# Will this change to a Trainium2 kernel pass its check?

The kernel runs 3 model parts in a row (fnetl, yuan, dsdec) on the 8 cores of one Trainium2 chip. It is written with Tile and Bass and kept as a source tree under src/, which a build step joins into one file. The check builds it, runs it in the instruction-level simulator with the race detector on, and compares the outputs with a reference. The source before the change passes.

## The change

~~~diff
--- a/src/common/places.py
+++ b/src/common/places.py
@@ -1,31 +1,31 @@
 PLACES = {
-    "f_mixed": 0, "d_lat.2": 0, "d_mix": 0, "y_recvb": 0, "d_y": 0, "d_opart": 128, "f_cos_d.3": 2560, "d_yT": 4096,
-    "vec_raw": 6656, "f_cos_t": 6784, "d_ql": 8192, "d_ctx": 8192, "d_pdiag": 8576, "y_cos_rows": 8960,
-    "f_part0": 8960, "f_y": 8960, "y_mixa": 8960, "y_sta": 8960, "d_qn": 8960, "d_krrow": 8960, "d_qr": 9088,
-    "d_krT": 9088, "d_newT": 9152, "f_xT1": 9216, "y_stalla": 9216, "parts_in": 9472, "d_part": 9472, "y_tail": 9472,
-    "vec_rows": 9856, "y_cos_rest": 10368, "f_x.3": 10496, "y_twice": 10496, "y_hsend": 11008, "y_n": 11648,
-    "f_x.1": 12544, "y_rows": 13568, "y_rsend": 13696, "f_xT0": 14592, "d_turn": 15232, "d_rope_vec": 15488,
-    "y_wu.3": 15616, "d_x4": 15616, "d_h4": 17152, "d_hid": 17920, "f_w_up.1": 21120, "f_part1": 21120,
-    "y_wd.1": 21120, "f_n": 25216, "d_wuv": 25216, "y_partb": 25216, "f_hid": 26240, "f_x.0": 27264, "f_cen": 27264,
-    "y_mallb": 27264, "d_wo.1": 27264, "f_sin_d.3": 29312, "d_latT.1": 31360, "d_pT": 31360, "f_b_b": 33408,
-    "d_wu.3": 34688, "y_wq.1": 35456, "y_mixb": 35456, "y_h2a": 35456, "y_stb": 35456, "y_ptb": 36480, "y_pa": 36480,
-    "y_sqb": 37248, "y_pta": 38528, "y_sqa": 38528, "f_recv1": 39552, "d_qrecv": 39552, "d_krraw": 40128,
-    "y_xallb": 40192, "d_pall": 40192, "d_rope_rows": 44800, "f_turned": 45056, "f_res": 46656, "y_sin_rest": 48064,
-    "y_wu.0": 48384, "d_new": 53888, "d_wd.3": 53888, "f_sin_t": 54912, "y_res": 54912, "d_h": 54912, "d_p": 54912,
-    "d_qsend": 56192, "d_rope": 56768, "d_qrp": 57024, "d_pnew": 57216, "d_which": 57408, "y_rot": 57472,
-    "y_mask": 57728, "y_wu.2": 57984, "f_cos_d.1": 63488, "y_stallb": 63488, "y_wd.4": 64512, "f_sin_d.2": 67584,
-    "d_lat.0": 68608, "d_wd.0": 68608, "f_cos_d.0": 71680, "d_wd.1": 72704, "f_g_b": 76800, "y_xalla": 76800,
-    "onesf": 78848, "y_wv.1": 79360, "y_xb": 79360, "d_sq": 80384, "d_gc": 81152, "y_xa": 82176, "d_x": 82432,
-    "ones": 83456, "y_wv.0": 83712, "y_hid": 83712, "d_wd.4": 87552, "f_sin_d.1": 87808, "d_lat.1": 87808,
-    "d_wd.5": 91648, "f_x.4": 91904, "f_x.2": 93952, "y_sin_rows": 96000, "d_ctxall": 96000, "y_wg.0": 96384,
-    "f_all1": 101888, "y_q": 101888, "d_latT.0": 101888, "d_wu.0": 101888, "y_v": 103168, "y_k": 104704,
-    "f_all0": 107008, "d_wd.2": 107392, "y_malla": 110080, "d_latT.2": 110080, "d_wu.2": 111488, "y_hall": 112128,
-    "f_cos_d.2": 117248, "y_cos": 117248, "d_rotn": 118272, "d_wg.2": 118272, "y_wk.1": 121344, "d_wkv": 121344,
-    "d_rotT": 123776, "d_wu.1": 123776, "y_wo.0": 125440, "f_w_up.0": 129536, "y_wd.2": 129920, "y_wu.1": 134016,
-    "y_resin": 139520, "d_wq.1": 139520, "d_wg.0": 139520, "y_wk.0": 140800, "y_sin": 144896, "f_w_down.0": 145536,
-    "y_wd.3": 145664, "y_wg.1": 149760, "ident": 155264, "y_wg.3": 155520, "f_w_down.1": 161024, "y_wd.5": 161024,
-    "vec": 165120, "power": 165312, "vec_blocks": 165376, "y_wg.2": 165568, "y_wo.1": 171072, "d_wo.0": 171072,
-    "f_sin_d.0": 175168, "y_wd.0": 175168, "f_recv0": 179264, "y_h": 179264, "d_wukT": 179264, "d_wg.1": 179264,
-    "d_wq.0": 181312, "y_wq.0": 184512, "d_wg.3": 184768, "f_own": 188608, "d_wuk": 188608,
+    "d_rope": 0, "d_pdiag": 0, "d_mix": 0, "d_h4": 0, "d_part": 0, "y_rot": 256, "d_gc": 256, "vec_raw": 512,
+    "y_cos": 512, "d_x4": 768, "d_rope_vec": 1152, "y_wg.3": 1280, "d_hid": 2304, "y_tail": 2304, "d_y": 2304,
+    "y_rows": 6400, "d_yT": 6400, "f_all0": 6784, "y_hsend": 6784, "y_sta": 6784, "d_sq": 6784, "y_mixa": 7040,
+    "y_sqa": 7296, "d_wuv": 7552, "y_rsend": 9600, "y_wd.3": 9600, "f_cen": 10880, "f_w_up.1": 11904, "y_q": 13696,
+    "y_hid": 13696, "f_y": 14976, "f_sin_d.2": 16000, "f_hid": 16000, "y_res": 17536, "d_h": 17536, "d_wg.2": 17536,
+    "d_qn": 18304, "d_krraw": 18304, "d_krrow": 18368, "d_qr": 18432, "d_wuk": 18816, "y_pa": 18816, "y_stb": 19584,
+    "f_x.3": 20096, "y_pta": 20864, "d_wukT": 20864, "y_sin": 21120, "y_sin_rows": 22144, "d_rope_rows": 22400,
+    "y_mask": 22656, "y_cos_rest": 22912, "y_cos_rows": 23040, "y_xa": 23040, "y_wg.2": 23296, "ident": 28800,
+    "y_wu.1": 29056, "ones": 34560, "f_all1": 34816, "y_n": 34816, "y_mallb": 34816, "d_wo.1": 34816,
+    "y_partb": 34816, "f_part0": 36864, "d_wo.0": 38912, "f_x.4": 39936, "y_twice": 39936, "f_sin_t": 41984,
+    "d_lat.0": 43008, "f_cos_d.1": 43264, "d_wd.1": 44288, "f_mixed": 47360, "y_recvb": 48384, "f_cos_t": 49920,
+    "f_w_up.0": 51200, "y_xallb": 51200, "f_w_down.0": 55296, "d_pall": 57856, "y_wg.0": 59392, "f_cos_d.2": 64896,
+    "y_wd.0": 64896, "y_hall": 68992, "d_wq.1": 68992, "d_wg.0": 68992, "f_xT1": 74112, "d_newT": 74496,
+    "d_opart": 74496, "d_krT": 74560, "y_sin_rest": 74752, "d_turn": 74880, "d_qsend": 75136, "d_ctx": 75264,
+    "vec": 75712, "f_x.0": 75904, "y_stallb": 75904, "y_xb": 76928, "onesf": 77952, "f_w_down.1": 78464, "d_x": 78464,
+    "y_wd.2": 79232, "f_xT0": 82560, "power": 83328, "y_wk.0": 83392, "y_wd.4": 83392, "f_g_b": 87488,
+    "y_wd.1": 87488, "f_res": 89536, "vec_rows": 90944, "d_ctxall": 91584, "y_wu.2": 91968, "f_sin_d.3": 97472,
+    "f_part1": 97472, "parts_in": 97472, "f_x.1": 101568, "d_ql": 103616, "y_stalla": 104384, "y_wg.1": 104640,
+    "d_which": 110144, "y_wu.3": 110208, "y_wu.0": 115712, "f_cos_d.3": 121216, "d_lat.2": 121216, "d_wd.3": 121216,
+    "f_cos_d.0": 125312, "d_wd.0": 125312, "d_pnew": 129408, "f_x.2": 129600, "y_xalla": 129600, "y_wv.1": 131648,
+    "y_ptb": 131648, "y_h2a": 131648, "y_sqb": 131648, "d_rotT": 131648, "d_wu.1": 131648, "y_mixb": 133696,
+    "f_own": 135744, "y_v": 135744, "vec_blocks": 137792, "y_wq.1": 137984, "y_wd.5": 137984, "y_wo.1": 142080,
+    "d_latT.2": 142080, "d_wu.2": 142080, "y_wq.0": 146176, "d_pT": 147584, "d_wd.2": 147584, "d_qrp": 150272,
+    "d_new": 150464, "f_sin_d.1": 151488, "d_lat.1": 151488, "d_wd.5": 151680, "f_n": 155584, "f_sin_d.0": 157632,
+    "d_rotn": 159680, "d_wg.1": 159680, "f_recv1": 162752, "y_h": 162752, "d_wkv": 162752, "d_latT.1": 165184,
+    "d_wu.0": 165184, "y_wo.0": 168000, "d_wu.3": 170688, "f_recv0": 172096, "y_k": 172096, "d_latT.0": 173376,
+    "d_wd.4": 176192, "y_wk.1": 177344, "y_resin": 181440, "d_wq.0": 181568, "d_wg.3": 181568, "y_wv.0": 182720,
+    "f_turned": 186816, "d_qrecv": 187712, "y_malla": 188288, "d_p": 188288, "f_b_b": 188416,
 }
 
--- a/src/common/stream.py
+++ b/src/common/stream.py
@@ -9,10 +9,17 @@
         self.ring = [tc.alloc_semaphore(f"stream_{i}") for i in range(RING)]
     def add(self, name, src, dst=None, clear=None):
         self.queue.append(Load(name, src, dst, clear))
+    def mark(self, name):
+        self.queue.append(name)
     def advance(self, stage):
-        now = -1 if stage is None else self.arena.plan.stages[stage]
-        while self.queue and self.arena.plan.free_after(self.queue[0].name) <= now:
+        self.now = -1 if stage is None else self.arena.plan.stages[stage]
+        while self.queue and not isinstance(self.queue[0], str) and self.arena.plan.free_after(self.queue[0].name) <= self.now:
             self.issue(self.queue.pop(0))
+    def gate(self, name, ap, stage):
+        assert self.queue[0] == name, self.queue[0]
+        self.queue.pop(0)
+        self.nc.sync.keepalive_nop([self.nc.sync.lower_ap(ap)])
+        self.advance(stage)
     def issue(self, load):
         tile = self.arena[load.name]
         sem = self.ring[self.issued % RING]
--- a/src/dsdec/plan.py
+++ b/src/dsdec/plan.py
@@ -25,7 +25,7 @@
     p.add("d_wkv", (P, KT * KVC + P - KVC), "y_attn", "d_q")
     p.add("d_gc", (B, C), "y_attn", "d_kv")
     p.add("d_wo", (P, HEADS, D), "d_in", "d_mix", parts=2)
-    p.add("d_wg", (P, KT, HIDC), "d_kv", "d_gu", parts=4)
+    p.add("d_wg", (P, KT, HIDC), ("d_kv", "d_kv", "d_attn", "d_attn"), "d_gu", parts=4)
     p.add("d_wu", (P, KT, HIDC), "d_ctx", "d_gu", parts=4)
     p.add("d_wd", (P, 6, D), "d_mix", "d_down", parts=6)
     p.add("d_rope", (P, P), "start", "d_kv")
@@ -37,7 +37,7 @@
     p.add("d_h", (P, KT, T), "d_in", "d_kv")
     p.add("d_qn", (P, HEADS, T), "d_q", "d_q")
     p.add("d_qr", (P, T), "d_q", "d_q")
-    p.add("d_qsend", (P, 8, SEND), "start", "d_q")
+    p.add("d_qsend", (P, 8, SEND), "start", "d_attn")
     p.add("d_qrecv", (P, 8, SEND), "y_qkv", "d_attn")
     p.add("d_krrow", (B, ROT), "d_kv", "d_kv")
     p.add("d_newT", (P, CT, B), "d_kv", "d_attn")
@@ -51,14 +51,14 @@
     p.add("d_pdiag", (ROWS, ROWS), "d_ctx", "d_ctx")
     p.add("d_pnew", (P, ROWS), "start", "d_ctx")
     p.add("d_which", (ROWS, B), "start", "d_ctx")
-    p.add("d_ctx", (P, 8, CT * B, 2), "d_ctx", "d_ctx")
+    p.add("d_ctx", (P, 8, CT * B, 2), "d_ctx", "d_gu")
     p.add("d_ctxall", (P, 8, CT * B, 2), "y_qkv", "d_mix")
     p.add("d_mix", (P, HEADS, T), "d_mix", "d_mix")
-    p.add("d_opart", (P, KT, T), "d_mix", "d_mix")
+    p.add("d_opart", (P, KT, T), "d_mix", "d_down")
     p.add("d_x4", (P, KT, T), "d_gu", "d_out", F32)
     p.add("d_h4", (P, KT, T), "d_gu", "d_gu")
     p.add("d_hid", (P, 6, T), "d_gu", "d_down")
-    p.add("d_part", (P, KT, T), "d_down", "d_down")
+    p.add("d_part", (P, KT, T), "d_down", "d_out")
     p.add("d_pall", (P, 8, KT, T), "d_gu", "d_out")
     p.add("d_yT", (P, KT, T), "d_out", "d_out")
     p.add("d_y", (T, D), "d_out", "d_out")
--- a/src/fnetl/plan.py
+++ b/src/fnetl/plan.py
@@ -23,13 +23,13 @@
     p.add("f_n", (ROWS, D), "f_dft", "f_dft")
     p.add("f_res", (P, DT * ROWS + PAD), "start", "f_out")
     for c in range(CHUNKS):
-        p.add(f"f_xT{c}", (P, KC, ROWS), "f_dft", "f_up")
+        p.add(f"f_xT{c}", (P, KC, ROWS), "f_dft", "f_down")
         p.add(f"f_all{c}", (P, 8, KC, ROWS), "f_dft", "f_up")
-        p.add(f"f_part{c}", (P, 8, KC, ROWS), "f_down", "f_down")
+        p.add(f"f_part{c}", (P, 8, KC, ROWS), "f_down", "f_out")
         p.add(f"f_recv{c}", (P, 8 * KC * ROWS + PAD), "start", "f_out")
     p.add("f_hid", (P, HT, T), "f_up", "f_down")
     p.add("f_cen", (ROWS, D), "f_out", "f_out", F32)
-    p.add("f_y", (ROWS, D), "f_out", "f_out")
+    p.add("f_y", (ROWS, D), "f_out", "y_attn")
 def loads(s, ins):
     s.add("f_cos_t", ins["fnetl_cos_t"][:, :])
     s.add("f_sin_t", ins["fnetl_sin_t"][:, :])
@@ -38,13 +38,13 @@
         for name, key in (("f_cos_d", "fnetl_cos_d"), ("f_sin_d", "fnetl_sin_d")):
             s.add(f"{name}.{i}", ins[key].rearrange("(p k) d -> p k d", p=P)[:, 2 * i : 2 * i + 2, :])
     in_parts(s, ins, "f_w_up", "fnetl_w_m0up", DT, 2)
-    in_parts(s, ins, "f_w_down", "fnetl_w_m0down", HT, 2)
 def in_parts(s, ins, name, key, tiles, parts):
     src = ins[key].rearrange("(p k) n -> p k n", p=P)
     per = tiles // parts
     for i in range(parts):
         s.add(f"{name}.{i}", src[:, per * i : per * (i + 1), :])
-def rows(s, ins):
+def late_loads(s, ins):
+    in_parts(s, ins, "f_w_down", "fnetl_w_m0down", HT, 2)
     s.add("f_g_b", ins["fnetl_g_b0"].rearrange("(o d) -> o d", o=1).to_broadcast([ROWS, D]))
     s.add("f_b_b", ins["fnetl_b_b0"].rearrange("(o d) -> o d", o=1).to_broadcast([ROWS, D]))
 
--- a/src/schedule.py
+++ b/src/schedule.py
@@ -26,6 +26,11 @@
     dplan.buffers(p)
     p.place()
     return p
+def gated_waits(s, ex, first, mark, ap, stage):
+    def last():
+        ex.wait(first + CHUNKS - 1)
+        s.gate(mark, ap, stage)
+    return [lambda c=c: ex.wait(first + c) for c in range(CHUNKS - 1)] + [last]
 def fnetl(tc, a, s, pool, ins, y0):
     nc = tc.nc
     outs_of = [a[f"f_all{c}"][:] for c in range(CHUNKS)] + [fmlp.received(a, c) for c in range(CHUNKS)]
@@ -45,7 +50,7 @@
         tables.masks(tc, a)
         dtables.build(tc, a)
         tables.ropes(tc, a)
-        fmlp.up(tc, a, [lambda c=c: ex.wait(c) for c in range(CHUNKS)])
+        fmlp.up(tc, a, gated_waits(s, ex, 0, "x1", a[f"f_all{CHUNKS - 1}"][:], "f_dft"))
         s.advance("f_up")
         for c in range(CHUNKS):
             fmlp.down(tc, a, c)
@@ -54,7 +59,7 @@
         s.advance("f_down")
         for k in range(8):
             qkv.fold(tc, a, "y_wq", k)
-        ffinish.run(tc, a, pool, [lambda c=c: ex.wait(CHUNKS + c) for c in range(CHUNKS)])
+        ffinish.run(tc, a, pool, gated_waits(s, ex, CHUNKS, "parts", fmlp.received(a, CHUNKS - 1), "f_down"))
         enter.scaled(tc, a, pool)
         ex.send(4, a["y_hall"][:], a["y_hsend"][:], GATHER, "R p k t -> S p R k t")
         enter.residual(tc, a)
@@ -65,7 +70,7 @@
         ex.send(6, y0[:, :], a["f_y"][:], GATHER, "R p d -> S (R p) d")
         for i in (4, 5, 6):
             ex.wait(i)
-    s.advance("f_out")
+    s.gate("y0", a["y_hall"][:], "f_out")
 def mlp_pieces(tc, a, ex, pool):
     def project():
         ex.wait(2)
@@ -159,18 +164,26 @@
     s.advance("b_rows")
     ex.wait(2)
     output.final(tc, a, outs[2])
+def load_order(s, ins):
+    fplan.loads(s, ins)
+    yplan.loads(s, ins)
+    s.mark("x1")
+    fplan.late_loads(s, ins)
+    yplan.attention_weights(s, ins)
+    yplan.gate_weights(s, ins)
+    s.mark("parts")
+    yplan.up_weights(s, ins)
+    s.mark("y0")
+    yplan.down_weights(s, ins)
+    dplan.cache_loads(s, ins)
+    dplan.weights(s, ins)
 def program(tc, ins, outs):
     nc = tc.nc
     with tc.tile_pool(name="arena", bufs=1) as sbuf, tc.tile_pool(name="banks", bufs=8, space=bass.MemoryType.PSUM) as psum, tc.tile_pool(name="small", bufs=2) as small, tc.tile_pool(name="work", bufs=1) as work:
         pool = Scratch(small, work)
         a = Arena(tc, make_plan(), sbuf, psum)
         s = Stream(tc, a)
-        fplan.loads(s, ins)
-        fplan.rows(s, ins)
-        yplan.loads(s, ins)
-        yplan.weights(s, ins)
-        dplan.cache_loads(s, ins)
-        dplan.weights(s, ins)
+        load_order(s, ins)
         y0 = nc.dram_tensor("y0_all", [640, 1024], BF16)
         y1 = nc.dram_tensor("y1_all", [8, 128, 3, 256], BF16)[:, :, :, :]
         with tc.manual_schedule(engines=ENGINES):
--- a/src/yuan/plan.py
+++ b/src/yuan/plan.py
@@ -16,7 +16,7 @@
     p.add("y_wo", (P, KT, 256), "start", "y_down", parts=2)
     p.add("y_wg", (P, KT, HIDC), "start", "d_mix", parts=4)
     p.add("y_wu", (P, KT, HIDC), "start", "d_mix", parts=4)
-    p.add("y_wd", (P, 6, D), "f_out", "d_down", parts=6)
+    p.add("y_wd", (P, 6, D), ("y_qkv",) * 3 + ("y_attn",) * 3, "d_down", parts=6)
     for n in ("y_cos", "y_sin"):
         p.add(f"{n}_rows", (P, 2, 64), "start", "f_up")
         p.add(f"{n}_rest", (64, 64), "start", "f_up")
@@ -25,8 +25,8 @@
     p.add("y_rot", (P, P), "start", "y_qkv")
     p.add("y_mask", (P, P), "start", "y_o")
     p.add("y_n", (80, 1024), "f_out", "f_out")
-    p.add("y_hsend", (P, 8, TOK), "f_out", "f_out")
-    p.add("y_rsend", (P, 4, 2, 2, TOK), "f_out", "f_out")
+    p.add("y_hsend", (P, 8, TOK), "f_out", "y_qkv")
+    p.add("y_rsend", (P, 4, 2, 2, TOK), "f_out", "y_qkv")
     p.add("y_hall", (P, 8, 8, TOK), "f_dft", "y_qkv")
     p.add("y_resin", (P, 8, 2, TOK), "f_dft", "y_qkv")
     p.add("y_res", (P, 2, T), "y_qkv", "y_down")
@@ -36,13 +36,13 @@
     p.add("y_v", (P, 3, HEADS * P), "y_qkv", "y_o")
     p.add("y_pta", (P, 3, P), "y_attn", "y_attn")
     p.add("y_ptb", (P, HEADS, 2, 256), "y_attn", "y_o")
-    p.add("y_mixa", (P, HEADS, 64), "y_attn", "y_attn")
-    p.add("y_mixb", (P, HEADS, 256), "y_attn", "y_o")
+    p.add("y_mixa", (P, HEADS, 64), "y_attn", "y_gu")
+    p.add("y_mixb", (P, HEADS, 256), "y_attn", "y_down")
     for g, n in (("a", 64), ("b", 256)):
         stage = {"a": "y_o", "b": "y_down"}[g]
         p.add(f"y_x{g}", (P, 2, n), stage, "b_rows")
         p.add(f"y_sq{g}", (P, 2, n), stage, stage)
-        p.add(f"y_st{g}", (1, n), stage, stage, F32)
+        p.add(f"y_st{g}", (1, n), stage, {"a": "y_down", "b": "d_kv"}[g], F32)
     p.add("y_h2a", (P, 8, 2, 64), "y_gu", "y_gu")
     p.add("y_malla", (P, 8, HEADS, 64), "y_qkv", "y_down")
     p.add("y_mallb", (P, 8, HEADS, 256), "y_qkv", "y_down")
@@ -53,15 +53,15 @@
     p.add("parts_in", (P, 8, KT, NEXT), "y_qkv", "d_gu")
     p.add("y_recvb", (P, 8, 2, BULK), "d_gu", "b_rows")
     p.add("y_hid", (P, 6, T), "y_gu", "d_down")
-    p.add("y_pa", (P, KT, NEXT), "y_down", "y_down")
-    p.add("y_partb", (P, 8, 2, BULK), "d_gu", "b_rows")
+    p.add("y_pa", (P, KT, NEXT), "y_down", "d_q")
+    p.add("y_partb", (P, 8, 2, BULK), "d_gu", "d_out")
     p.add("y_rows", (P, 3, 256), "b_rows", "b_rows")
     p.add("y_tail", (NEXT, D), "b_rows", "b_rows")
 def loads(s, ins):
     for name, key in (("y_cos", "yuan_cos"), ("y_sin", "yuan_sin")):
         s.add(f"{name}_rows", ins[key][:256, :].rearrange("(t p) e -> p t e", p=P))
         s.add(f"{name}_rest", ins[key][256:, :])
-def weights(s, ins):
+def attention_weights(s, ins):
     for w in "qkv":
         src = ins[f"yuan_w_{w}"].rearrange("(h p k) n -> p h k n", h=2, p=P)
         for h in range(2):
@@ -69,7 +69,10 @@
     src = ins["yuan_w_o"].rearrange("(k p) n -> p k n", p=P)
     for h in range(2):
         s.add(f"y_wo.{h}", src[:, 8 * h : 8 * h + 8])
+def gate_weights(s, ins):
     by_block(s, ins, "y_wg", "yuan_w_gate", 2)
+def up_weights(s, ins):
     by_block(s, ins, "y_wu", "yuan_w_up", 2)
+def down_weights(s, ins):
     by_rows(s, ins, "y_wd", "yuan_w_down", 6)
 
~~~

## Review

The diff changes buffer places, stage ranges in the plans, and splits the load stream with marks and gates. The first question is what src/schedule.py shows about the order of stages and exchanges.

~~~text
$ cat -n src/schedule.py | sed -n '1,80p'
1	from concourse import bass
2	from src.common import consts
3	from src.common.arena import Arena, Plan, Scratch
4	from src.common.base import BF16, ENGINES
5	from src.common.exchange import exchange
6	from src.common.ordering import Filler
7	from src.common.softmax import normalized
8	from src.common.stream import Stream
9	from src.dsdec import attend as dattend, cache, newkey, output, query, tables as dtables
10	from src.dsdec import plan as dplan
11	from src.dsdec.config import ROWS, SCALE
12	from src.fnetl import dft, finish as ffinish, mlp as fmlp
13	from src.fnetl import plan as fplan
14	from src.fnetl.config import CHUNKS
15	from src.yuan import attend, enter, finish as yfinish, mlp as ymlp, oproj, qkv, tables
16	from src.yuan import plan as yplan
17	from src.yuan.mlp import SLOTS
18	STAGES = ("start", "f_dft", "f_up", "f_down", "f_out", "y_qkv", "y_attn", "y_o", "y_gu", "y_down",
19	          "d_in", "d_q", "d_kv", "d_attn", "d_ctx", "d_mix", "d_gu", "d_down", "b_rows", "d_out", "end")
20	GATHER, TO_EACH = "repeat", "rearrange"
21	def make_plan():
22	    p = Plan(STAGES)
23	    consts.plan(p, "start", "end")
24	    fplan.buffers(p)
25	    yplan.buffers(p)
26	    dplan.buffers(p)
27	    p.place()
28	    return p
29	def fnetl(tc, a, s, pool, ins, y0):
30	    nc = tc.nc
31	    outs_of = [a[f"f_all{c}"][:] for c in range(CHUNKS)] + [fmlp.received(a, c) for c in range(CHUNKS)]
32	    outs_of += [a["y_hall"][:], a["y_resin"][:], y0[:, :]]
33	    with exchange(tc, outs_of, len(outs_of)) as ex:
34	        dft.turn_tables(nc, a)
35	        dft.mix_positions(nc, a)
36	        halves = dft.mix_features(nc, a)
37	        consts.widen(tc, a)
38	        dft.norm(nc, a, pool, halves)
39	        for c in range(CHUNKS):
40	            dft.turn_norm(nc, a, c)
41	            ex.send(c, a[f"f_all{c}"][:], a[f"f_xT{c}"][:], GATHER, "R p k t -> S p R k t")
42	        dft.residual(nc, a)
43	        s.advance("f_dft")
44	        consts.turn_blocks(tc, a)
45	        tables.masks(tc, a)
46	        dtables.build(tc, a)
47	        tables.ropes(tc, a)
48	        fmlp.up(tc, a, [lambda c=c: ex.wait(c) for c in range(CHUNKS)])
49	        s.advance("f_up")
50	        for c in range(CHUNKS):
51	            fmlp.down(tc, a, c)
52	            flat = a[f"f_part{c}"][:].rearrange("p s k t -> p s (k t)")
53	            ex.send(CHUNKS + c, fmlp.received(a, c), flat, TO_EACH, "R p S x -> S p R x")
54	        s.advance("f_down")
55	        for k in range(8):
56	            qkv.fold(tc, a, "y_wq", k)
57	        ffinish.run(tc, a, pool, [lambda c=c: ex.wait(CHUNKS + c) for c in range(CHUNKS)])
58	        enter.scaled(tc, a, pool)
59	        ex.send(4, a["y_hall"][:], a["y_hsend"][:], GATHER, "R p k t -> S p R k t")
60	        enter.residual(tc, a)
61	        ex.send(5, a["y_resin"][:].rearrange("p r m t -> p r (m t)"), a["y_rsend"][:].rearrange("p s d m t -> p (s d) (m t)"), TO_EACH, "R p S x -> S p R x")
62	        for w in "kv":
63	            for k in range(8):
64	                qkv.fold(tc, a, f"y_w{w}", k)
65	        ex.send(6, y0[:, :], a["f_y"][:], GATHER, "R p d -> S (R p) d")
66	        for i in (4, 5, 6):
67	            ex.wait(i)
68	    s.advance("f_out")
69	def mlp_pieces(tc, a, ex, pool):
70	    def project():
71	        ex.wait(2)
72	        oproj.run(tc, a, "b")
73	        ex.send(3, a["y_xallb"][:], a["y_xb"][:], GATHER, "R p m t -> S p R m t")
74	        ex.send(4, a["y_stallb"][:], a["y_stb"][:], GATHER, "R p t -> S (R p) t")
75	    def scale():
76	        ex.wait(3)
77	        ex.wait(4)
78	        ymlp.scale_input(tc, a, pool, "b")
79	    mlp = [project, scale] + [lambda j=j: ymlp.gate_up_b(tc, a, pool, j) for j in range(6)]
80	    return Filler(mlp + [lambda r=r, m=m: ymlp.down_b(tc, a, r, m) for r, m in SLOTS])
~~~

Lines 29 to 68 show the order: sends 0 and 1 of f_xT, advance f_dft, fmlp.up with the waits, advance f_up, down with its sends, advance f_down, finish, sends 4 to 6 and their waits. How does the rest of schedule.py order sends, waits and advances after f_out?

~~~text
$ cat -n src/schedule.py | sed -n '80,159p'
80	    return Filler(mlp + [lambda r=r, m=m: ymlp.down_b(tc, a, r, m) for r, m in SLOTS])
81	def bulk_rows(tc, a, ex, y1, outs):
82	    part = a["y_partb"][:].rearrange("p s m t -> p s (m t)")
83	    ex.send(0, a["y_recvb"][:].rearrange("p r m t -> p r (m t)"), part, TO_EACH, "R p S x -> S p R x")
84	    yfinish.tail(tc, a, outs[1])
85	    ex.wait(0)
86	    yfinish.rows(tc, a)
87	    ex.send(1, y1.rearrange("r p t c -> r p (t c)"), a["y_rows"][:].rearrange("p t c -> p (t c)"), GATHER, "R p x -> S R p x")
88	    ex.wait(1)
89	    yfinish.store(tc, y1, outs[1])
90	def last_tokens(tc, a, s, ex, pool, cached, mlp):
91	    nc = tc.nc
92	    bulk = attend.Bulk(nc, a, pool)
93	    attention = Filler(bulk.pieces())
94	    bank = attend.last_scores(nc, a)
95	    bulk.scores(0)
96	    attend.last_mix(nc, a, attend.last_weights(nc, a, pool, bank))
97	    ex.send(0, a["y_malla"][:], a["y_mixa"][:], GATHER, "R p m t -> S p R m t")
98	    attention.take(3)
99	    s.advance("y_attn")
100	    ex.wait(0)
101	    oproj.run(tc, a, "a")
102	    ex.send(1, a["y_xalla"][:], a["y_xa"][:], GATHER, "R p m t -> S p R m t")
103	    ex.send(5, a["y_stalla"][:], a["y_sta"][:], GATHER, "R p t -> S (R p) t")
104	    attention.rest()
105	    ex.send(2, a["y_mallb"][:], a["y_mixb"][:], GATHER, "R p m t -> S p R m t")
106	    s.advance("y_o")
107	    ex.wait(1)
108	    ex.wait(5)
109	    ymlp.scale_input(tc, a, pool, "a")
110	    ymlp.gate_up_a(tc, a, pool)
111	    cached.take(2)
112	    s.advance("y_gu")
113	    ymlp.down_a(tc, a)
114	    ex.send(6, a["parts_in"][:], a["y_pa"][:], GATHER, "R p k t -> S p R k t")
115	    mlp.take(1)
116	    cached.take(3)
117	    s.advance("y_down")
118	    ex.wait(6)
119	def dsdec(tc, a, s, ex, pool, cached, mlp):
120	    nc = tc.nc
121	    query.enter(tc, a, pool, lambda: cached.take(4))
122	    s.advance("d_in")
123	    query.run(tc, a, lambda: cached.take(2))
124	    ex.send(7, a["d_qrecv"][:], a["d_qsend"][:], TO_EACH, "R p S x -> S p R x")
125	    cached.rest()
126	    s.advance("d_q")
127	    mlp.take(2)
128	    ex.wait(7)
129	    dattend.gather_queries(nc, a)
130	    newkey.rows(tc, a, pool)
131	    banks = []
132	    for lo in (0, 512):
133	        dattend.scores(nc, a, banks, lo)
134	    newkey.columns(tc, a)
135	    dattend.scores(nc, a, banks, 1024)
136	    s.advance("d_kv")
137	    normalized(nc, pool, banks, ROWS, SCALE)
138	    mlp.take(1)
139	    s.advance("d_attn")
140	    dattend.context(nc, a)
141	    flat = a["d_ctx"][:].rearrange("p s k h -> p s (k h)")
142	    ex.send(8, a["d_ctxall"][:].rearrange("p r k h -> p r (k h)"), flat, TO_EACH, "R p S x -> S p R x")
143	    s.advance("d_ctx")
144	    mlp.take(2)
145	    ex.wait(8)
146	    output.mix(tc, a)
147	    ex.send(9, a["parts_in"][:], a["d_opart"][:], GATHER, "R p k t -> S p R k t")
148	    mlp.take(2)
149	    s.advance("d_mix")
150	    ex.wait(9)
151	def ends(tc, a, s, ex, pool, mlp, y1, outs):
152	    output.gate_up(tc, a, pool, lambda: mlp.take(6), lambda: mlp.take(2))
153	    s.advance("d_gu")
154	    output.down(tc, a)
155	    ex.send(2, a["d_pall"][:], a["d_part"][:], GATHER, "R p k t -> S p R k t")
156	    mlp.rest()
157	    s.advance("d_down")
158	    bulk_rows(tc, a, ex, y1, outs)
159	    s.advance("b_rows")
~~~

The printed part of schedule.py leaves open how the program ends and issues its first loads. Where does the program body first call advance, and how is the queue filled?

~~~text
$ cat -n src/schedule.py | sed -n '159,215p'
159	    s.advance("b_rows")
160	    ex.wait(2)
161	    output.final(tc, a, outs[2])
162	def program(tc, ins, outs):
163	    nc = tc.nc
164	    with tc.tile_pool(name="arena", bufs=1) as sbuf, tc.tile_pool(name="banks", bufs=8, space=bass.MemoryType.PSUM) as psum, tc.tile_pool(name="small", bufs=2) as small, tc.tile_pool(name="work", bufs=1) as work:
165	        pool = Scratch(small, work)
166	        a = Arena(tc, make_plan(), sbuf, psum)
167	        s = Stream(tc, a)
168	        fplan.loads(s, ins)
169	        fplan.rows(s, ins)
170	        yplan.loads(s, ins)
171	        yplan.weights(s, ins)
172	        dplan.cache_loads(s, ins)
173	        dplan.weights(s, ins)
174	        y0 = nc.dram_tensor("y0_all", [640, 1024], BF16)
175	        y1 = nc.dram_tensor("y1_all", [8, 128, 3, 256], BF16)[:, :, :, :]
176	        with tc.manual_schedule(engines=ENGINES):
177	            consts.build(tc, a)
178	            me = nc.gpsimd.partition_id()
179	            nc.gpsimd.dma_start(out=a["f_own"][:], in_=ins["fnetl_x"][bass.ds(me * 80, 80), :])
180	            consts.load(tc, a, ins)
181	            dtables.load(nc, nc.gpsimd, a, ins)
182	            ffinish.pads(nc, a)
183	            s.advance(None)
184	            s.advance("start")
185	            fnetl(tc, a, s, pool, ins, y0)
186	        windows = [a[n][:] for n in ("y_malla", "y_xalla", "y_mallb", "y_xallb", "y_stallb", "y_stalla", "parts_in", "d_qrecv", "d_ctxall")]
187	        with exchange(tc, windows, 10) as ex, tc.manual_schedule(engines=ENGINES):
188	            qkv.run(tc, a, pool)
189	            s.advance("y_qkv")
190	            cached, mlp = Filler(cache.pieces(tc, a)), mlp_pieces(tc, a, ex, pool)
191	            last_tokens(tc, a, s, ex, pool, cached, mlp)
192	            nc.sync.dma_start(out=outs[0][:, :], in_=y0[:, :])
193	            dsdec(tc, a, s, ex, pool, cached, mlp)
194	        with exchange(tc, [a["y_recvb"][:], y1.rearrange("r p t c -> r p (t c)"), a["d_pall"][:]], 3) as ex, tc.manual_schedule(engines=ENGINES):
195	            ends(tc, a, s, ex, pool, mlp, y1, outs)
~~~

The schedule lines call Stream.advance with stage names but do not show what a load waits for. What does issue in src/common/stream.py do with the ring of semaphores and with the clear argument?

~~~text
$ cat -n src/common/stream.py | sed -n '1,60p'
1	from src.common.base import P
2	RING = 10
3	class Load:
4	    def __init__(self, name, src, dst, clear):
5	        self.name, self.src, self.dst, self.clear = name, src, dst, clear
6	class Stream:
7	    def __init__(self, tc, arena):
8	        self.tc, self.nc, self.arena, self.queue, self.issued = tc, tc.nc, arena, [], 0
9	        self.ring = [tc.alloc_semaphore(f"stream_{i}") for i in range(RING)]
10	    def add(self, name, src, dst=None, clear=None):
11	        self.queue.append(Load(name, src, dst, clear))
12	    def advance(self, stage):
13	        now = -1 if stage is None else self.arena.plan.stages[stage]
14	        while self.queue and self.arena.plan.free_after(self.queue[0].name) <= now:
15	            self.issue(self.queue.pop(0))
16	    def issue(self, load):
17	        tile = self.arena[load.name]
18	        sem = self.ring[self.issued % RING]
19	        self.issued += 1
20	        if load.clear:
21	            self.nc.gpsimd.memset(load.clear(tile), 0.0)
22	        with self.tc.tile_critical(name=f"load_{self.issued}", done={(sem, 16): [tile]}):
23	            self.nc.sync.dma_start(out=load.dst(tile) if load.dst else tile[:], in_=load.src).then_inc(sem, 16)
24	def by_block(s, ins, name, key, step):
25	    w = ins[key].rearrange("(b p m) n -> p b m n", p=P, m=2)
26	    for i in range(8 // step):
27	        view = lambda t: t[:].rearrange("p (b m) n -> p b m n", m=2)
28	        s.add(name if step == 8 else f"{name}.{i}", w[:, i * step : (i + 1) * step], view)
29	def by_rows(s, ins, name, key, tiles):
30	    w = ins[key]
31	    rows = w.shape[0]
32	    for i in range(tiles):
33	        n = min(P, rows - P * i)
34	        clear = (lambda t, n=n: t[: P - n, :, :]) if n < P else None
35	        s.add(f"{name}.{i}", w[P * i : P * i + n, :], lambda t, n=n: t[P - n :, 0, :], clear)
~~~

The schedule lines use Arena and Plan without showing how a stage range becomes a place. How does src/common/arena.py place tiles, compute free_after and check overlaps against PLACES?

~~~text
$ cat -n src/common/arena.py | sed -n '1,80p'
1	from src.common.base import BF16, F32, P
2	from src.common.places import PLACES
3	SBUF_BYTES = 188 * 1024
4	BANK_BYTES = 2048
5	BANKS = 8
6	def size_of(dtype):
7	    return 4 if dtype == F32 else 2
8	class Buffer:
9	    def __init__(self, name, shape, dtype, first, last):
10	        self.name, self.shape, self.dtype, self.first, self.last, self.at = name, list(shape), dtype, first, last, None
11	        n = size_of(dtype)
12	        for s in self.shape[1:]:
13	            n *= s
14	        self.bytes = (n + 63) // 64 * 64
15	    def meets(self, other):
16	        return self.first <= other.last and other.first <= self.last
17	class Plan:
18	    def __init__(self, stages):
19	        self.stages = {s: i for i, s in enumerate(stages)}
20	        self.buffers, self.parts = {}, {}
21	    def add(self, name, shape, first, last, dtype=BF16, parts=1):
22	        assert name not in self.parts, name
23	        self.parts[name] = parts
24	        shape = list(shape)
25	        if parts > 1:
26	            assert shape[1] % parts == 0
27	            shape[1] //= parts
28	        for i in range(parts):
29	            one = f"{name}.{i}" if parts > 1 else name
30	            born = first[i] if isinstance(first, tuple) else first
31	            self.buffers[one] = Buffer(one, shape, dtype, self.stages[born], self.stages[last])
32	    def place(self):
33	        buffers = list(self.buffers.values())
34	        assert PLACES.keys() == self.buffers.keys(), sorted(PLACES.keys() ^ self.buffers.keys())
35	        for b in buffers:
36	            b.at = PLACES[b.name]
37	            assert b.at + b.bytes <= SBUF_BYTES, f"{b.name} ends at {b.at + b.bytes}"
38	        for i, b in enumerate(buffers):
39	            for o in buffers[:i]:
40	                assert not (b.meets(o) and b.at < o.at + o.bytes and o.at < b.at + b.bytes), f"{b.name} and {o.name} collide"
41	    def free_after(self, name):
42	        b = self.buffers[name]
43	        older = [o.last for o in self.buffers.values() if o is not b and o.at < b.at + b.bytes and b.at < o.at + o.bytes and o.last < b.first]
44	        return max(older, default=-1)
45	class Arena:
46	    def __init__(self, tc, plan, sbuf, psum):
47	        self.tc, self.plan, self.sbuf, self.psum, self.tiles = tc, plan, sbuf, psum, {}
48	    def __getitem__(self, name):
49	        if name not in self.tiles:
50	            b = self.plan.buffers[name]
51	            self.tiles[name] = self.sbuf.tile(b.shape, b.dtype, name=name, offset=b.at)
52	        return self.tiles[name]
53	    def at(self, name, k):
54	        parts = self.plan.parts[name]
55	        if parts == 1:
56	            return self[name][:, k]
57	        per = self.plan.buffers[f"{name}.0"].shape[1]
58	        return self[f"{name}.{k // per}"][:, k % per]
59	    def bank(self, shape, dtype=F32, name="bank"):
60	        n = 1
61	        for s in shape[1:]:
62	            n *= s
63	        assert n * size_of(dtype) <= BANK_BYTES and shape[0] <= P
64	        return self.psum.tile(list(shape), dtype, name=name, tag="bank")
65	class Scratch:
66	    def __init__(self, small, work):
67	        self.small, self.work = small, work
68	    def tile(self, shape, dtype, name):
69	        n = size_of(dtype)
70	        for s in shape[1:]:
71	            n *= s
72	        return (self.work if n > 1024 else self.small).tile(shape, dtype, name=name)
~~~

Plan.place checks overlaps by stage ranges, Arena allocates at first use, and Stream.issue takes ring semaphores in turn. Hazards to settle: the gates' keepalive_nop, stage ranges against real lifetimes, windows written by peers, and order on sync. What stage ranges do the fnetl tiles have?

~~~text
$ cat -n src/fnetl/plan.py | sed -n '1,60p'
1	from src.common.base import F32, MESH, P
2	from src.fnetl.config import CHUNKS, D, DT, HIDC, HT, KC, PAD, ROWS, T, TT
3	SPEC = {
4	    "fnetl_cos_t": (MESH, None),
5	    "fnetl_sin_t": (MESH, None),
6	    "fnetl_w_m0up": (None, MESH),
7	    "fnetl_b_m0up": (MESH,),
8	    "fnetl_w_m0down": (MESH, None),
9	}
10	def buffers(p):
11	    p.add("f_cos_t", (ROWS, T), "start", "f_dft")
12	    p.add("f_sin_t", (ROWS, T), "start", "f_dft")
13	    p.add("f_x", (P, TT, D), "start", "f_dft", parts=TT)
14	    p.add("f_own", (ROWS, D), "start", "f_dft")
15	    p.add("f_cos_d", (P, DT, D), "start", "f_dft", parts=4)
16	    p.add("f_sin_d", (P, DT, D), "start", "f_dft", parts=4)
17	    p.add("f_w_up", (P, DT, HIDC), "start", "f_up", parts=2)
18	    p.add("f_w_down", (P, HT, D), "start", "f_down", parts=2)
19	    p.add("f_g_b", (ROWS, D), "f_dft", "f_out")
20	    p.add("f_b_b", (ROWS, D), "f_dft", "f_out")
21	    p.add("f_turned", (P, TT, 2 * ROWS), "f_dft", "f_dft")
22	    p.add("f_mixed", (P, DT, 2 * ROWS), "f_dft", "f_dft")
23	    p.add("f_n", (ROWS, D), "f_dft", "f_dft")
24	    p.add("f_res", (P, DT * ROWS + PAD), "start", "f_out")
25	    for c in range(CHUNKS):
26	        p.add(f"f_xT{c}", (P, KC, ROWS), "f_dft", "f_up")
27	        p.add(f"f_all{c}", (P, 8, KC, ROWS), "f_dft", "f_up")
28	        p.add(f"f_part{c}", (P, 8, KC, ROWS), "f_down", "f_down")
29	        p.add(f"f_recv{c}", (P, 8 * KC * ROWS + PAD), "start", "f_out")
30	    p.add("f_hid", (P, HT, T), "f_up", "f_down")
31	    p.add("f_cen", (ROWS, D), "f_out", "f_out", F32)
32	    p.add("f_y", (ROWS, D), "f_out", "f_out")
33	def loads(s, ins):
34	    s.add("f_cos_t", ins["fnetl_cos_t"][:, :])
35	    s.add("f_sin_t", ins["fnetl_sin_t"][:, :])
36	    in_parts(s, ins, "f_x", "fnetl_x", TT, TT)
37	    for i in range(4):
38	        for name, key in (("f_cos_d", "fnetl_cos_d"), ("f_sin_d", "fnetl_sin_d")):
39	            s.add(f"{name}.{i}", ins[key].rearrange("(p k) d -> p k d", p=P)[:, 2 * i : 2 * i + 2, :])
40	    in_parts(s, ins, "f_w_up", "fnetl_w_m0up", DT, 2)
41	    in_parts(s, ins, "f_w_down", "fnetl_w_m0down", HT, 2)
42	def in_parts(s, ins, name, key, tiles, parts):
43	    src = ins[key].rearrange("(p k) n -> p k n", p=P)
44	    per = tiles // parts
45	    for i in range(parts):
46	        s.add(f"{name}.{i}", src[:, per * i : per * (i + 1), :])
47	def rows(s, ins):
48	    s.add("f_g_b", ins["fnetl_g_b0"].rearrange("(o d) -> o d", o=1).to_broadcast([ROWS, D]))
49	    s.add("f_b_b", ins["fnetl_b_b0"].rearrange("(o d) -> o d", o=1).to_broadcast([ROWS, D]))
~~~

Gates assert that a mark is at the head of the queue, so each load ahead of it has to be issued by then. What ranges and load order do the yuan tiles have?

~~~text
$ cat -n src/yuan/plan.py | sed -n '1,80p'
1	from src.common.base import BLOCK_AXES, F32, MESH, P
2	from src.common.stream import by_block, by_rows
3	from src.yuan.config import BULK, D, HEADS, HIDC, KT, NEXT, T, TOK
4	SPEC = {
5	    "yuan_w_q": (None, MESH),
6	    "yuan_w_k": (None, MESH),
7	    "yuan_w_v": (None, MESH),
8	    "yuan_w_o": (None, BLOCK_AXES),
9	    "yuan_w_gate": (None, MESH),
10	    "yuan_w_up": (None, MESH),
11	    "yuan_w_down": (MESH, None),
12	}
13	def buffers(p):
14	    for w in "qkv":
15	        p.add(f"y_w{w}", (P, KT, HEADS * P), "start", "y_qkv", parts=2)
16	    p.add("y_wo", (P, KT, 256), "start", "y_down", parts=2)
17	    p.add("y_wg", (P, KT, HIDC), "start", "d_mix", parts=4)
18	    p.add("y_wu", (P, KT, HIDC), "start", "d_mix", parts=4)
19	    p.add("y_wd", (P, 6, D), "f_out", "d_down", parts=6)
20	    for n in ("y_cos", "y_sin"):
21	        p.add(f"{n}_rows", (P, 2, 64), "start", "f_up")
22	        p.add(f"{n}_rest", (64, 64), "start", "f_up")
23	        p.add(n, (P, T), "f_up", "y_qkv")
24	    p.add("y_twice", (P, 3, 2, 64), "f_up", "f_up")
25	    p.add("y_rot", (P, P), "start", "y_qkv")
26	    p.add("y_mask", (P, P), "start", "y_o")
27	    p.add("y_n", (80, 1024), "f_out", "f_out")
28	    p.add("y_hsend", (P, 8, TOK), "f_out", "f_out")
29	    p.add("y_rsend", (P, 4, 2, 2, TOK), "f_out", "f_out")
30	    p.add("y_hall", (P, 8, 8, TOK), "f_dft", "y_qkv")
31	    p.add("y_resin", (P, 8, 2, TOK), "f_dft", "y_qkv")
32	    p.add("y_res", (P, 2, T), "y_qkv", "y_down")
33	    p.add("y_h", (P, 8, T), "y_qkv", "y_qkv")
34	    p.add("y_q", (P, HEADS, T), "y_qkv", "y_o")
35	    p.add("y_k", (P, HEADS, T), "y_qkv", "y_o")
36	    p.add("y_v", (P, 3, HEADS * P), "y_qkv", "y_o")
37	    p.add("y_pta", (P, 3, P), "y_attn", "y_attn")
38	    p.add("y_ptb", (P, HEADS, 2, 256), "y_attn", "y_o")
39	    p.add("y_mixa", (P, HEADS, 64), "y_attn", "y_attn")
40	    p.add("y_mixb", (P, HEADS, 256), "y_attn", "y_o")
41	    for g, n in (("a", 64), ("b", 256)):
42	        stage = {"a": "y_o", "b": "y_down"}[g]
43	        p.add(f"y_x{g}", (P, 2, n), stage, "b_rows")
44	        p.add(f"y_sq{g}", (P, 2, n), stage, stage)
45	        p.add(f"y_st{g}", (1, n), stage, stage, F32)
46	    p.add("y_h2a", (P, 8, 2, 64), "y_gu", "y_gu")
47	    p.add("y_malla", (P, 8, HEADS, 64), "y_qkv", "y_down")
48	    p.add("y_mallb", (P, 8, HEADS, 256), "y_qkv", "y_down")
49	    p.add("y_xalla", (P, 8, 2, 64), "y_qkv", "d_mix")
50	    p.add("y_xallb", (P, 8, 2, 256), "y_qkv", "d_mix")
51	    p.add("y_stalla", (8, 64), "y_qkv", "d_mix", F32)
52	    p.add("y_stallb", (8, 256), "y_qkv", "d_mix", F32)
53	    p.add("parts_in", (P, 8, KT, NEXT), "y_qkv", "d_gu")
54	    p.add("y_recvb", (P, 8, 2, BULK), "d_gu", "b_rows")
55	    p.add("y_hid", (P, 6, T), "y_gu", "d_down")
56	    p.add("y_pa", (P, KT, NEXT), "y_down", "y_down")
57	    p.add("y_partb", (P, 8, 2, BULK), "d_gu", "b_rows")
58	    p.add("y_rows", (P, 3, 256), "b_rows", "b_rows")
59	    p.add("y_tail", (NEXT, D), "b_rows", "b_rows")
60	def loads(s, ins):
61	    for name, key in (("y_cos", "yuan_cos"), ("y_sin", "yuan_sin")):
62	        s.add(f"{name}_rows", ins[key][:256, :].rearrange("(t p) e -> p t e", p=P))
63	        s.add(f"{name}_rest", ins[key][256:, :])
64	def weights(s, ins):
65	    for w in "qkv":
66	        src = ins[f"yuan_w_{w}"].rearrange("(h p k) n -> p h k n", h=2, p=P)
67	        for h in range(2):
68	            s.add(f"y_w{w}.{h}", src[:, h])
69	    src = ins["yuan_w_o"].rearrange("(k p) n -> p k n", p=P)
70	    for h in range(2):
71	        s.add(f"y_wo.{h}", src[:, 8 * h : 8 * h + 8])
72	    by_block(s, ins, "y_wg", "yuan_w_gate", 2)
73	    by_block(s, ins, "y_wu", "yuan_w_up", 2)
74	    by_rows(s, ins, "y_wd", "yuan_w_down", 6)
~~~

The births of d_wg.2 and d_wg.3 move from d_kv to d_attn, so the d loads may come later. What ranges and load order do the dsdec tiles have?

~~~text
$ cat -n src/dsdec/plan.py | sed -n '1,80p'
1	from src.common.base import F32, MESH, P
2	from src.common.stream import by_block, by_rows
3	from src.dsdec.config import B, C, CT, D, HEADS, HIDC, KT, KVC, ROT, ROWS, S, SEND, ST, T
4	SPEC = {
5	    "dsdec_w_q": (None, MESH),
6	    "dsdec_w_kv": (None, MESH),
7	    "dsdec_lat_past": (MESH, None, None),
8	    "dsdec_rot_past": (MESH, None, None),
9	    "dsdec_w_uk": (None, MESH, None),
10	    "dsdec_w_uv": (None, MESH, None),
11	    "dsdec_w_o": (MESH, None),
12	    "dsdec_w_gate": (None, MESH),
13	    "dsdec_w_up": (None, MESH),
14	    "dsdec_w_down": (MESH, None),
15	}
16	def buffers(p):
17	    p.add("d_lat", (P, B, ST, C), "f_up", "d_ctx", parts=B)
18	    p.add("d_latT", (P, B, CT, S), ("y_gu", "d_in", "d_q"), "d_attn", parts=B)
19	    p.add("d_rotn", (P, B, ST, ROT), "f_out", "d_q")
20	    p.add("d_rotT", (ROT, B, S), "d_q", "d_attn")
21	    p.add("d_wuk", (P, CT, HEADS, P), "f_out", "y_gu")
22	    p.add("d_wukT", (P, HEADS, C), "y_gu", "d_q")
23	    p.add("d_wuv", (P, CT, HEADS, P), "f_out", "d_mix")
24	    p.add("d_wq", (P, KT, HEADS * 192), "y_attn", "d_q", parts=2)
25	    p.add("d_wkv", (P, KT * KVC + P - KVC), "y_attn", "d_q")
26	    p.add("d_gc", (B, C), "y_attn", "d_kv")
27	    p.add("d_wo", (P, HEADS, D), "d_in", "d_mix", parts=2)
28	    p.add("d_wg", (P, KT, HIDC), "d_kv", "d_gu", parts=4)
29	    p.add("d_wu", (P, KT, HIDC), "d_ctx", "d_gu", parts=4)
30	    p.add("d_wd", (P, 6, D), "d_mix", "d_down", parts=6)
31	    p.add("d_rope", (P, P), "start", "d_kv")
32	    p.add("d_turn", (P, P), "start", "f_up")
33	    p.add("d_rope_rows", (2, 4, 32), "start", "f_up")
34	    p.add("d_rope_vec", (P, 2), "start", "f_up", F32)
35	    p.add("d_x", (P, KT, T), "d_in", "b_rows")
36	    p.add("d_sq", (P, KT, T), "d_in", "d_gu")
37	    p.add("d_h", (P, KT, T), "d_in", "d_kv")
38	    p.add("d_qn", (P, HEADS, T), "d_q", "d_q")
39	    p.add("d_qr", (P, T), "d_q", "d_q")
40	    p.add("d_qsend", (P, 8, SEND), "start", "d_q")
41	    p.add("d_qrecv", (P, 8, SEND), "y_qkv", "d_attn")
42	    p.add("d_krrow", (B, ROT), "d_kv", "d_kv")
43	    p.add("d_newT", (P, CT, B), "d_kv", "d_attn")
44	    p.add("d_new", (P, C), "start", "d_ctx")
45	    p.add("d_krT", (ROT, B), "d_kv", "d_attn")
46	    p.add("d_krraw", (ROT, B), "d_kv", "d_kv")
47	    p.add("d_ql", (P, B, CT, 32), "start", "d_attn")
48	    p.add("d_qrp", (ROT, B, 32), "start", "d_attn")
49	    p.add("d_p", (ROWS, S + 1), "d_attn", "d_ctx")
50	    p.add("d_pT", (P, ST, ROWS), "d_ctx", "d_ctx")
51	    p.add("d_pdiag", (ROWS, ROWS), "d_ctx", "d_ctx")
52	    p.add("d_pnew", (P, ROWS), "start", "d_ctx")
53	    p.add("d_which", (ROWS, B), "start", "d_ctx")
54	    p.add("d_ctx", (P, 8, CT * B, 2), "d_ctx", "d_ctx")
55	    p.add("d_ctxall", (P, 8, CT * B, 2), "y_qkv", "d_mix")
56	    p.add("d_mix", (P, HEADS, T), "d_mix", "d_mix")
57	    p.add("d_opart", (P, KT, T), "d_mix", "d_mix")
58	    p.add("d_x4", (P, KT, T), "d_gu", "d_out", F32)
59	    p.add("d_h4", (P, KT, T), "d_gu", "d_gu")
60	    p.add("d_hid", (P, 6, T), "d_gu", "d_down")
61	    p.add("d_part", (P, KT, T), "d_down", "d_down")
62	    p.add("d_pall", (P, 8, KT, T), "d_gu", "d_out")
63	    p.add("d_yT", (P, KT, T), "d_out", "d_out")
64	    p.add("d_y", (T, D), "d_out", "d_out")
65	def cache_loads(s, ins):
66	    for b in range(B):
67	        s.add(f"d_lat.{b}", ins["dsdec_lat_past"][b].rearrange("(p t) c -> p t c", p=P), lambda x: x[:, 0])
68	    s.add("d_rotn", ins["dsdec_rot_past"].rearrange("b (p t) c -> p b t c", p=P))
69	    s.add("d_wuk", ins["dsdec_w_uk"].rearrange("(p k) h e -> p k h e", p=P))
70	    s.add("d_wuv", ins["dsdec_w_uv"].rearrange("(p k) h e -> p k h e", p=P))
71	def weights(s, ins):
72	    by_block(s, ins, "d_wq", "dsdec_w_q", 4)
73	    w = ins["dsdec_w_kv"].rearrange("(b p m) n -> p b (m n)", p=P, m=2)
74	    s.add("d_wkv", w, lambda t: t[:, : KT * KVC].rearrange("p (b x) -> p b x", b=8), lambda t: t[:, KT * KVC :])
75	    s.add("d_gc", ins["dsdec_g_c"].rearrange("(o d) -> o d", o=1).to_broadcast([B, C]))
76	    by_rows(s, ins, "d_wo", "dsdec_w_o", 2)
77	    by_block(s, ins, "d_wg", "dsdec_w_gate", 2)
78	    by_block(s, ins, "d_wu", "dsdec_w_up", 2)
79	    by_rows(s, ins, "d_wd", "dsdec_w_down", 6)
~~~

The plans show f_w_down, y_wq, y_wk, y_wv, y_wo, y_wg and y_wu born at start and f_g_b at f_dft, and d_wkv ends in d_q while d_wg starts at d_kv. How often and when does fmlp.up call each wait, since the gate pops its mark once?

~~~text
$ cat -n src/fnetl/mlp.py | sed -n '1,30p'
1	from src.common.base import ACT, P
2	from src.common.consts import column
3	from src.common.pe import chain
4	from src.fnetl.config import CHUNKS, DT, HALF, HT, KC, ROWS
5	def up(tc, a, waits):
6	    nc = tc.nc
7	    banks = [[a.bank((P, 4, ROWS)) for _ in range(2)] for _ in range(HT)]
8	    for c in range(CHUNKS):
9	        waits[c]()
10	        for m in range(HT):
11	            for h in range(2):
12	                pairs = [(a.at("f_w_up", KC * c + j)[:, m::HT], a[f"f_all{c}"][:, 4 * h : 4 * h + 4, j, :]) for j in range(KC)]
13	                chain(nc, banks[m][h][:], pairs, first=c == 0, last=c == CHUNKS - 1)
14	    for m in range(HT):
15	        for h in range(2):
16	            out = a["f_hid"][:, m, h * HALF : (h + 1) * HALF].rearrange("p (r t) -> p r t", r=4)
17	            nc.scalar.activation(out, banks[m][h][:], ACT.Gelu_apprx_tanh, bias=column(a, "fnetl_b_m0up", m))
18	def down(tc, a, c):
19	    nc = tc.nc
20	    for j in range(KC):
21	        for h in range(2):
22	            bank = a.bank((P, 4, ROWS))
23	            cols = slice(h * HALF, (h + 1) * HALF)
24	            chain(nc, bank[:], ((a.at("f_w_down", m)[:, KC * c + j :: DT], a["f_hid"][:, m, cols]) for m in range(HT)))
25	            (nc.vector.tensor_copy if h else nc.scalar.copy)(a[f"f_part{c}"][:, 4 * h : 4 * h + 4, j, :], bank[:])
26	def received(a, c):
27	    return a[f"f_recv{c}"][:, : 8 * KC * ROWS].rearrange("p (r x) -> p r x", r=8)
~~~

The second gate sits in the list given to ffinish.run. When does that function call each wait, and what does it read of f_g_b and f_recv?

~~~text
$ cat -n src/fnetl/finish.py | sed -n '1,40p'
1	from src.common.base import ALU, P
2	from src.common.consts import EPS
3	from src.common.norms import layer_stats
4	from src.common.pe import weave
5	from src.fnetl.config import CHUNKS, DT, KC, ROWS
6	def add_up(nc, a, waits):
7	    halves = [a.bank((P, KC, P)) for _ in range(CHUNKS)]
8	    block = lambda name, i: a[name][:, ROWS * i : ROWS * i + P]
9	    weave(nc, [(bank[:, j, :], block("f_res", KC * c + j), a["ident"][:], j == 0) for c, bank in enumerate(halves) for j in range(KC)])
10	    for c, bank in enumerate(halves):
11	        waits[c]()
12	        weave(nc, [(bank[:, j, :], block(f"f_recv{c}", KC * r + j), a["ident"][:], False) for j in range(KC) for r in range(8)])
13	    return halves
14	def pads(nc, a):
15	    nc.gpsimd.memset(a["f_res"][:, DT * ROWS :], 0.0)
16	    for c in range(CHUNKS):
17	        nc.gpsimd.memset(a[f"f_recv{c}"][:, 8 * KC * ROWS :], 0.0)
18	def run(tc, a, pool, waits):
19	    nc = tc.nc
20	    halves = add_up(nc, a, waits)
21	    mean, rstd = layer_stats(nc, a, pool, [b[:ROWS].rearrange("p j c -> p (j c)") for b in halves], ROWS, EPS)
22	    natural = lambda name, c: a[name][:].rearrange("t (p k) -> t p k", k=DT)[:, :, KC * c : KC * c + KC]
23	    for c, bank in enumerate(halves):
24	        rows = bank[:ROWS].rearrange("t k p -> t p k")
25	        nc.vector.scalar_tensor_tensor(natural("f_cen", c), rows, mean, natural("f_g_b", c), ALU.subtract, ALU.mult)
26	        nc.vector.scalar_tensor_tensor(natural("f_y", c), natural("f_cen", c), rstd, natural("f_b_b", c), ALU.mult, ALU.add)
~~~

Both loops call one wait per chunk, each wait once (src/fnetl/mlp.py line 9, finish.py line 11), and f_recv pads are set at start. The ranges of the yuan tiles have to cover their uses once places move. Which functions of src/yuan/mlp.py touch each tile?

~~~text
$ grep -rnE '^def |a\[f?"|a\.at\(|ex\.|lambda' src/yuan/mlp.py
9:def scale_input(tc, a, pool, g):
15:        chain(nc, total[:, i : i + 1], [(a[f"y_stall{g}"][:, P * i : P * i + rows], a["onesf"][:8, 0:1])])
21:        nc.vector.scalar_tensor_tensor(a[H2[g]][:, r, m, :], a[f"y_xall{g}"][:, r, m, :], gain, everywhere[:], ALU.mult, ALU.mult)
22:def products(nc, a, w, out, g, j):
23:    chain(nc, out, ((a.at(w, 2 * block_of(r) + m)[:, HID[j] : HID[j] + P], a[H2[g]][:, r, m, :]) for r, m in SLOTS))
24:def gate_up_a(tc, a, pool):
30:    silu_times(nc, pool, a["y_hid"][:, :, 256:], banks[0][:], banks[1][:], "y_a")
31:def gate_up_b(tc, a, pool, j):
36:    silu_times(nc, pool, a["y_hid"][:, j, :256], banks[0][:], banks[1][:], "y_b")
37:def down_a(tc, a):
42:            pairs = [(a.at("y_wd", j)[:, 256 * b + m : 256 * (b + 1) : 2], a["y_hid"][:, j, BULK:]) for j in range(6)]
44:    nc.vector.tensor_copy(a["y_pa"][:], bank[:])
45:def down_b(tc, a, r, m):
49:    chain(nc, bank[:], ((a.at("y_wd", j)[:, 256 * b + m : 256 * (b + 1) : 2], a["y_hid"][:, j, :BULK]) for j in range(6)))
50:    (nc.vector.tensor_copy if m else nc.scalar.copy)(a["y_partb"][:, r, m, :], bank[:])
~~~

Lines for yuan mlp fit their ranges. The f_g_b, f_b_b and f_w_down loads now stand behind the x1 mark, which waits for sends that the DFT makes. Does src/fnetl/dft.py use any tile loaded behind that mark, and which tiles does it use?

~~~text
$ cat -n src/fnetl/dft.py | sed -n '1,60p'
1	from src.common.base import ACT, ALU, BF16, P
2	from src.common.consts import EPS, column
3	from src.common.norms import layer_stats
4	from src.common.pe import chain, flip, weave
5	from src.fnetl.config import D, DT, KC, ROWS, TT
6	def turn_tables(nc, a):
7	    for j, (name, sign) in enumerate((("f_cos_t", 1.0), ("f_sin_t", -1.0))):
8	        bank = a.bank((P, TT, ROWS), BF16)
9	        for t in range(TT):
10	            flip(nc, bank[:, t, :], a[name][:, t::TT], a["ident"][:ROWS, :ROWS])
11	        nc.vector.tensor_scalar(a["f_turned"][:, :, j * ROWS : (j + 1) * ROWS], bank[:], sign, None, ALU.mult)
12	def mix_positions(nc, a):
13	    banks = [a.bank((P, n, 2 * ROWS)) for n in (3, 3, 2)]
14	    steps = []
15	    for t in range(TT):
16	        for k in range(DT):
17	            steps.append((banks[k // 3][:, k % 3, :], a.at("f_x", t)[:, k::DT], a["f_turned"][:, t, :], t == 0 and k % 3 == 0))
18	    weave(nc, steps)
19	    for i, bank in enumerate(banks):
20	        n = bank.shape[1]
21	        (nc.vector.tensor_copy if i % 2 else nc.scalar.copy)(a["f_mixed"][:, 3 * i : 3 * i + n, :], bank[:])
22	def mix_features(nc, a):
23	    halves = [a.bank((ROWS, 512)) for _ in range(2)]
24	    cols = [slice(h * 512, h * 512 + 512) for h in range(2)]
25	    for h, bank in enumerate(halves):
26	        chain(nc, bank[:], [(a["ident"][:ROWS, :ROWS], a["f_own"][:, cols[h]])], last=False)
27	    for k in range(DT):
28	        for j, w in enumerate(("f_cos_d", "f_sin_d")):
29	            for h, bank in enumerate(halves):
30	                lhsT = a["f_mixed"][:, k, j * ROWS : (j + 1) * ROWS]
31	                chain(nc, bank[:], [(lhsT, a.at(w, k)[:, cols[h]])], first=False, last=k == DT - 1 and j == 1)
32	    return halves
33	def norm(nc, a, pool, halves):
34	    mean, rstd = layer_stats(nc, a, pool, [h[:] for h in halves], ROWS, EPS)
35	    shift = pool.tile([ROWS, 1], a["vec"].dtype, name="f_shift")
36	    nc.vector.scalar_tensor_tensor(shift[:], mean, -1.0, rstd, ALU.mult, ALU.mult)
37	    nc.vector.tensor_scalar(a["f_n"][:, :512], halves[0][:], mean, rstd, ALU.subtract, ALU.mult)
38	    nc.scalar.activation(a["f_n"][:, 512:], halves[1][:], ACT.Identity, bias=shift[:], scale=rstd)
39	def turn_norm(nc, a, c):
40	    bank = a.bank((P, KC, ROWS), BF16)
41	    for j in range(KC):
42	        flip(nc, bank[:, j, :], a["f_n"][:, KC * c + j :: DT], a["ident"][:ROWS, :ROWS])
43	    for j in range(KC):
44	        k = KC * c + j
45	        g = column(a, "fnetl_g_a0", k)
46	        if j % 2:
47	            nc.scalar.activation(a[f"f_xT{c}"][:, j, :], bank[:, j, :], ACT.Identity, bias=column(a, "fnetl_b_a0", k), scale=g)
48	        else:
49	            nc.vector.tensor_scalar(a[f"f_xT{c}"][:, j, :], bank[:, j, :], g, column(a, "fnetl_b_a0", k), ALU.mult, ALU.add)
50	def residual(nc, a):
51	    for k in range(DT):
52	        c, j = k // KC, k % KC
53	        nc.vector.tensor_scalar(a["f_res"][:, ROWS * k : ROWS * (k + 1)], a[f"f_xT{c}"][:, j, :], column(a, "fnetl_b_m0down", k), None, ALU.add)
~~~

The DFT stays inside its ranges. What stays open is the full overlap table, which Plan.place asserts, and how Tile lowers the nop on SP. The question for the check is whether the changed kernel passes.

## Verdict

1. The change moves the tiles, alters stage ranges and splits the load queue with marks x1, parts and y0, each opened by a keepalive_nop on nc.sync.
2. Marks: fmlp.up and add_up call each wait once (src/fnetl/mlp.py line 9, finish.py line 11). Loads between the marks are born at start, or at f_dft for f_g_b and f_b_b, so free_after lets them issue at the gate before; the head assert holds.
3. Deadlock: the x1 nop waits for f_all1. The DFT code ahead of the send uses f_cos, f_sin, f_x, f_own and f_mixed, loaded ahead of x1 or, for f_own and f_mixed, made outside the queue. f_w_down, f_g_b and y_wq are used after their gates in trace order, so no cycle was found.
4. Late births: y_wd.3 to y_wd.5 are born at y_attn, so free_after lets them issue at advance y_qkv at the latest, and down_a reads them in y_down; d_wg.2 and d_wg.3 are born at d_attn, may issue by advance d_kv and are read in d_gu. From y_wd on the queue is not in birth order: the cache loads behind it (d_lat born at f_up, d_rotn, d_wuk and d_wuv at f_out) have earlier births and are issued once y_wd has left the head.
5. Bytes: Plan.place asserts that no two tiles whose stage ranges meet share bytes. The longer ranges of the send sources keep their bytes from reuse for longer. The uses read lie inside their ranges. Exchange windows are born at or before their opening.
6. Open: the whole overlap table was not summed, and the lowering of the nop was not read. Both are weighed as likely harmless; the kernel likely passes.

Forecast: passes.

## The check

~~~text
tile_stack_fnetl_yuan_dsdec.py: 38 modules, 1398 lines
Relative error of output 0 in the simulator: 3.906e-03
Relative error of output 1 in the simulator: 7.314e-03
Relative error of output 2 in the simulator: 7.976e-03
1 passed
~~~

## What the pass rests on

The check passed with relative errors of 3.906e-03, 7.314e-03 and 7.976e-03, so the verdict held, and the open points did not fire. The question now is whether the place of attention_weights before the parts mark is what keeps the folds of y_wq behind its loads.

The safety of the split queue rests on each weight between the marks standing behind a mark whose gate is traced before its first reader. attention_weights stands between x1 and parts, so y_wq loads at the x1 gate inside fmlp.up, ahead of the qkv.fold calls on y_wq that follow advance("f_down"). Behind parts, the loads are issued inside ffinish.run, which is traced after those folds. Tile then has no earlier write of y_wq to make a fold wait for, and the fold should read bytes that nothing has written.

~~~diff
--- a/src/schedule.py
+++ b/src/schedule.py
@@ -169,9 +169,9 @@
     yplan.loads(s, ins)
     s.mark("x1")
     fplan.late_loads(s, ins)
-    yplan.attention_weights(s, ins)
     yplan.gate_weights(s, ins)
     s.mark("parts")
+    yplan.attention_weights(s, ins)
     yplan.up_weights(s, ins)
     s.mark("y0")
     yplan.down_weights(s, ins)
~~~

Bad read: the build likely succeeds, and the simulator should stop the first qkv.fold on y_wq.0 with an uninitialized read of SBUF near offset 146176, with no semaphore deadlock and no RaceCondition.

~~~text
tile_stack_fnetl_yuan_dsdec.py: 38 modules, 1398 lines
E   concourse.bass_interp.WorkerFailure: Worker process crashed during simulation: 1 (exit code 1), 2 (exit code 1), 3 (exit code 1), 4 (exit code 1), 5 (exit code 1), 6 (exit code 1), 7 (exit code 1), 8 (exit code 1)
E   Worker 1 raised RuntimeError: Attempt to read data for sbuf tensor y_wq.0_695 (id: 78) accessed memory that's uninitialized [len(self.mem_ids) = 256]
E   caused by RuntimeError: in instruction I-697: OpDebugInfo(OpDebugInfoData { op_name: None, tensorizer_id: None, filename: Some("tile_stack_fnetl_yuan_dsdec.py"), lineno: Some(1043), bass_funcname: Some("yuan_qkv__fold"), kernel_name: Some("test_tile_stack_fnetl_yuan_dsdec:timed_kernel"), 
E   (The other workers' errors are in this exception's `raised`, and on stderr.)
1 failed
~~~

## Why

In src/schedule.py the changed load_order puts attention_weights between the marks x1 and parts. The y_wq tiles are born at start, so the x1 gate, called inside fmlp.up, issues their loads, and the qkv.fold calls on y_wq are traced later. That version passed. With attention_weights moved behind parts, whose gate is called inside ffinish.run after those folds, all eight workers crashed; worker 1 reported an uninitialized read of y_wq.0 in yuan_qkv__fold. The two runs differ in that placement alone. They do not isolate what the new PLACES, the altered stage ranges or the keepalive_nop on nc.sync contribute to the pass. In these runs, and in the source before the change, the kernel passed where the y_wq loads were traced before the folds; it failed where they were traced after them.

Read before the verdict: src/schedule.py:1-80, src/schedule.py:80-159, src/schedule.py:159-215, src/common/stream.py:1-60, src/common/arena.py:1-80, src/fnetl/plan.py:1-60, src/yuan/plan.py:1-80, src/dsdec/plan.py:1-80, src/fnetl/mlp.py:1-30, src/fnetl/finish.py:1-40, src/fnetl/dft.py:1-60.
